# Will this change to a Trainium2 kernel pass its check?

The kernel runs 3 model parts in a row (w2v, aftf, olmo1) on the 8 cores of one Trainium2 chip. It is written with Tile and Bass and kept as a source tree under src/, which a build step joins into one file. The check builds it, runs it in the instruction-level simulator with the race detector on, and compares the outputs with a reference. The source before the change passes.

## The change

~~~diff
--- a/src/aftf/own.py
+++ b/src/aftf/own.py
@@ -26,7 +26,7 @@
         for block in self.w_o:
             block.done()
         return first
-    def second_norm(self):
+    def second_norm(self, fill):
         cols, wide = self.env.cols, [P, KT, OWN]
         load = tables.switch(self.env, tables.LOGEXP)
         self.norm.mean()
--- a/src/aftf/plan.py
+++ b/src/aftf/plan.py
@@ -13,47 +13,53 @@
         env = self.env
         env.cols.load(env, env.hold, 7, "rest", VECTORS + more_vectors, env.nc.sync)
         self.near = Near(env, side)
-    def enter(self, x, space, land):
+    def enter(self, x, space, land, w2v):
         env, self.x, self.space = self.env, x, space
         load = tables.switch(env, tables.LOGEXP)
         norm = own.first_norm(env, space, x)
         h = space.tile([P, KT, OWN], BF16, "aftf_h")
         self.mixed = space.tile([P, TOKENS], BF16, "aftf_mix")
         norm.mean()
-        norm.variance(load, then=tables.GELU)
+        w2v.turn_next()
+        norm.variance(load)
+        w2v.root()
+        tables.switch(env, tables.GELU)
         own.gather_norm(env, norm, h, land)
+        w2v.norm_rest()
         self.features = Features(env, space.over(), self.weights, land, self.near.turned)
     def keys(self):
         self.features.keys()
         self.env.stream.more(2, self.features.first)
         return self.features.first
-    def mix(self, land):
+    def mix(self, land, fill):
         f = self.features
         f.values()
         f.turn_keys()
+        fill(1)
         f.denominator()
         f.gates()
         f.turn_values()
+        fill(1)
         f.mix(self.mixed[:])
         self.env.links.scatter([(land[:], self.mixed[:])], "R p (S a) -> S p R a")
     def project(self, land):
         self.own = own.Own(self.env, self.space.over(), self.x, self.weights.w_o, land)
-        self.env.stream.more(2, self.own.project())
-    def second_norm(self, land):
-        self.own.second_norm()
+        self.env.stream.more(3, self.own.project())
+    def second_norm(self, land, fill):
+        self.own.second_norm(fill)
         self.env.links.gather_halves(land, self.own.h)
         self.shared = SharedMlp(self.env, self.own.space.over(), self.weights, land, self.env.cols["aftf_b_mup"])
     def mlp(self, land, fold, rest):
         env, m = self.env, self.shared
         m.biases()
-        fold.step(18)
-        env.stream.more(3, m.up())
-        fold.step(4)
+        fold.step(8)
+        env.stream.more(4, m.up())
+        fold.step(8)
         m.down()
         m.send(land)
         rest()
-        fold.step(20)
+        fold.step(24)
         y = env.hold.tile([P, KT, OWN], BF16, "y1")
-        env.stream.more(1, m.add_up(land, self.own.z, y))
+        env.stream.more(2, m.add_up(land, self.own.z, y))
         return y
 
--- a/src/common/mlp.py
+++ b/src/common/mlp.py
@@ -13,9 +13,9 @@
     return loads
 class Pass:
     LEAD = 2
-    def __init__(self, env, blocks, h, b_up, acc, banks, space, js=range(HID // BLOCK), cols=slice(None), release=True):
+    def __init__(self, env, blocks, h, b_up, acc, banks, space, js=range(HID // BLOCK), cols=slice(None), release=True, opens=True):
         n = cols.stop - cols.start
-        self.env, self.blocks, self.h, self.b_up, self.acc, self.cols, self.release = env, blocks, h, b_up, acc, cols, release
+        self.env, self.blocks, self.h, self.b_up, self.acc, self.cols, self.release, self.opens = env, blocks, h, b_up, acc, cols, release, opens
         self.tiles, self.at = [j * TILES + i for j in js for i in range(TILES)], 0
         name = f"mlp{cols.start}_{self.tiles[0]}"
         self.new_ups = lambda: [env.arena.bank(b, [P, n], F32, f"{name}_up{b}") for b in banks]
@@ -57,7 +57,7 @@
         self.touched += [self.blocks[2 * j + 1].slot, hid, *self.acc.held]
         wait(nc.tensor, self.act, self.gelu_at.get(n))
         for m in range(KT):
-            start = t == 0 and self.acc.opens_bank(m)
+            start = self.opens and t == 0 and self.acc.opens_bank(m)
             w = self.blocks[2 * j + 1].view[:, i, m * P : (m + 1) * P]
             last = nc.tensor.matmul(self.acc[m][:, self.cols], w, hid[:], start=start, stop=t == HID_TILES - 1, skip_group_check=True)
         self.pe.up(last)
--- a/src/common/norm.py
+++ b/src/common/norm.py
@@ -27,46 +27,50 @@
         names, self.taken = self.taken, []
         return {t: (minus[:, i : i + 1], rstd[:, i : i + 1]) for i, t in enumerate(names)}
 class FeatureNorm:
-    def __init__(self, env, space, bank, z, zb, eps, name, gain=None, bias=None):
+    def __init__(self, env, space, bank, z, zb, eps, name, gain=None, bias=None, kept=None):
         self.env, self.z, self.zb, self.eps, self.n, self.gain, self.bias = env, z, zb, eps, z.shape[2], gain, bias
-        wide = [P, KT, self.n]
+        kept, wide = kept or space, [P, KT, self.n]
         parts = 2 if self.n > P else 1
         self.parts = [slice(i * KT // parts, (i + 1) * KT // parts) for i in range(parts)]
-        self.c = space.tile(wide, F32, f"{name}_centred")
-        self.cg = self.c if gain is None else space.tile(wide, F32, f"{name}_gained")
+        self.c = kept.tile(wide, F32, f"{name}_centred")
         self.sq = space.tile(wide, BF16, f"{name}_square")
-        self.rstd = space.tile([P, self.n], F32, f"{name}_rstd")
+        self.rstd = kept.tile([P, self.n], F32, f"{name}_rstd")
         self.stat = lambda what: env.arena.bank(bank, [P, self.n], F32, f"{name}_{what}")
     def _average(self, x, what):
         out = self.stat(what)
         for k in range(KT):
             self.env.nc.tensor.matmul(out[:], self.env.consts.mean[:], x[:, k, :], start=k == 0, stop=k == KT - 1)
         return out
-    def _spread(self, row):
-        return row.unsqueeze(1).broadcast_to([P, KT // len(self.parts), self.n])
+    def _columns(self, column, half):
+        return column[:, half].unsqueeze(2).broadcast_to([P, KT // len(self.parts), self.n])
     def mean(self):
         nc, mean = self.env.nc, self._average(self.zb, "mean")
+        row = mean[:].unsqueeze(1).broadcast_to([P, KT // len(self.parts), self.n])
         for half in self.parts:
-            nc.vector.tensor_tensor(self.c[:, half, :], self.z[:, half, :], self._spread(mean[:]), ALU.subtract)
+            nc.vector.tensor_tensor(self.c[:, half, :], self.z[:, half, :], row, ALU.subtract)
             nc.scalar.activation(self.sq[:, half, :], self.c[:, half, :], ACT.Square)
+    def gained(self):
         for half in self.parts if self.gain is not None else ():
-            g = self.gain[:, half].unsqueeze(2).broadcast_to([P, KT // len(self.parts), self.n])
-            nc.vector.tensor_tensor(self.cg[:, half, :], self.c[:, half, :], g, ALU.mult)
-    def variance(self, load=None, then=None):
-        var = self._average(self.sq, "var")
-        first, last = inverse_std(self.env, self.rstd[:], var[:], self.eps)
+            self.env.nc.vector.tensor_tensor(self.c[:, half, :], self.c[:, half, :], self._columns(self.gain, half), ALU.mult)
+    def spread(self):
+        self.var = self._average(self.sq, "var")
+    def root(self, load=None, then=None):
+        first, last = inverse_std(self.env, self.rstd[:], self.var[:], self.eps)
         if load is not None:
             keep_behind(self.env, first, load)
         return tables.switch(self.env, then, behind=last) if then else None
+    def variance(self, load=None, then=None):
+        self.spread()
+        self.gained()
+        return self.root(load, then)
     def finish(self, out):
-        nc = self.env.nc
+        nc, row = self.env.nc, self.rstd[:].unsqueeze(1).broadcast_to([P, KT // len(self.parts), self.n])
         for half in self.parts:
-            nc.vector.tensor_tensor(out[:, half, :], self.cg[:, half, :], self._spread(self.rstd[:]), ALU.mult)
-        for k in range(KT if self.bias is not None else 0):
-            if k < KT // 2:
-                nc.scalar.activation(out[:, k, :], out[:, k, :], ACT.Identity, bias=self.bias[:, k : k + 1])
-            else:
-                nc.vector.tensor_scalar(out[:, k, :], out[:, k, :], self.bias[:, k : k + 1], None, ALU.add)
+            product = out if self.bias is None else self.c
+            last = nc.vector.tensor_tensor(product[:, half, :], self.c[:, half, :], row, ALU.mult)
+        for half in self.parts if self.bias is not None else ():
+            last = nc.vector.tensor_tensor(out[:, half, :], self.c[:, half, :], self._columns(self.bias, half), ALU.add)
+        return last
 def bias_through(env, bank, weights, shift, own, out, name):
     tiles = out.shape[1]
     ps = env.arena.bank(bank, [P, tiles], F32, f"{name}_ps")
--- a/src/common/project.py
+++ b/src/common/project.py
@@ -13,9 +13,9 @@
             m = slice(i * self.per, min((i + 1) * self.per, KT))
             if m.start < KT:
                 fn(bank[:, : m.stop - m.start, :], m)
-def project(env, acc, weights, act):
+def project(env, acc, weights, act, ms=range(KT)):
     first = None
-    for m in range(KT):
+    for m in ms:
         for k in range(KT):
             mm = env.nc.tensor.matmul(acc[m], weights(k)[:, m * P : (m + 1) * P], act(k), start=k == 0, stop=k == KT - 1)
             first = first or mm
--- a/src/olmo1/glu.py
+++ b/src/olmo1/glu.py
@@ -27,12 +27,12 @@
                 self._silu(i)
                 self._mult(i)
         return start
-    def rest(self):
+    def rest(self, tiles):
         env, nc = self.env, self.env.nc
         pe, act, dve = (env.counters[n] for n in ("pe", "act", "dve"))
         silu_at, mult_at = {}, {}
         with section(env, "glu", pe, act, dve) as done:
-            for i in range(2, HID_TILES):
+            for i in tiles:
                 wait(nc.tensor, act, silu_at.get(i - 2))
                 gate = pe.up(self._products(i, 0)[-1])
                 wait(nc.tensor, dve, mult_at.get(i - 2))
@@ -48,7 +48,7 @@
             free(done, pe, [*self.unit, *self.sides[0], *self.sides[1]])
             free(done, act, [*self.sides[0], *self.silus])
             free(done, dve, [*self.sides[1], *self.silus, self.hid])
-        for block in self.blocks:
+        for block in self.blocks[: tiles.stop]:
             block.done()
         return self.hid
 class Down:
--- a/src/olmo1/plan.py
+++ b/src/olmo1/plan.py
@@ -1,7 +1,7 @@
 from src.common.base import BF16, D, P
 from src.common.rows import to_rows
 from src.olmo1 import entry, finish, glu
-from src.olmo1.config import OWN, ROW_TILES, WIDTH
+from src.olmo1.config import HID_TILES, OWN, ROW_TILES, WIDTH
 from src.olmo1.fold import Fold
 from src.olmo1.loads import Weights, loads
 from src.w2v.config import NEXT_BYTES_AT, REST_BYTES
@@ -16,10 +16,8 @@
         entry.norm_gather(self.env, self.space, y1, land)
         self.rows = to_rows(self.env, self.space, 4, y1[:], OWN, "y1", copies=2)
     def hidden(self, land):
-        self.fold.step(10)
         self.products = glu.Hidden(self.env, self.space, self.weights.glu, land)
         first = self.products.first()
-        self.fold.step(12)
         self.env.stream.resume(first)
         return first
     def send_rows(self, lands, behind):
@@ -27,7 +25,9 @@
         parts = lands.y1.rearrange("(r t) d -> r t d", t=OWN)
         return self.env.links.to_first([(lambda r: parts[r], self.rows[:, 0:D])], behind)
     def first_half(self):
-        self.hid = self.products.rest()
+        for i in range(2, HID_TILES, 2):
+            self.fold.step(8)
+            self.hid = self.products.rest(range(i, i + 2))
         self.parts = [self.space.tile([P, WIDTH], BF16, f"part{t}") for t in range(ROW_TILES)]
         self.down = glu.Down(self.env, self.weights.down, self.hid)
         return self.down.first(self.parts[0])
--- a/src/schedule.py
+++ b/src/schedule.py
@@ -33,20 +33,19 @@
             aftf.near.exponentials()
             w2v.project(lands.mix)
             w2v.mlp()
-            aftf.enter(w2v.next_tokens(), w2v.space.over(), lands.h1)
-            w2v.fill(8)
-            w2v.turn_next()
+            aftf.enter(w2v.next_tokens(), w2v.space.over(), lands.h1, w2v)
+            w2v.fill(6)
             aftf.near.turn()
             aftf.features.biases()
             odd_sent = w2v.send_next(y0, aftf.keys())
-            aftf.mix(lands.mix1)
+            aftf.mix(lands.mix1, w2v.fill)
             env.links.arrive(odd_sent, [y0])
             w2v.fill(6)
             aftf.project(lands.mix1)
         with session(env, SecondLands(env, y0), 12) as lands:
             fold = olmo1.start_fold(aftf.own.space)
-            aftf.second_norm(lands.h2)
-            w2v.fill(8)
+            aftf.second_norm(lands.h2, w2v.fill)
+            w2v.fill(11)
             y1 = aftf.mlp(lands.share, fold, w2v.finish)
             olmo1.enter(y1, lands.unit)
             first = olmo1.hidden(lands.unit)
--- a/src/w2v/config.py
+++ b/src/w2v/config.py
@@ -17,6 +17,5 @@
 HEAD_ROWS = 1024
 REST_BYTES = 2 * 2048
 NEXT_BYTES_AT = 34 * 1024
-FULL = 2
 VECTORS = ["w2v_b_o", "w2v_g_m", "w2v_b_m", "w2v_b_up", "w2v_b_down"]
 
--- a/src/w2v/own.py
+++ b/src/w2v/own.py
@@ -1,7 +1,7 @@
 import concourse.bass as bass
-from src.common import tables
 from src.common.base import ALU, BF16, D, F32, KT, P
 from src.common.norm import FeatureNorm
+from src.common.order import wait_for
 from src.common.project import Accumulators, project
 from src.common.rows import from_rows
 from src.w2v.config import EPS, EVEN, HEAD_ROWS, ODD, OWN, TAIL
@@ -22,23 +22,23 @@
     for parity, at in ((0, TAIL), (1, TAIL + EVEN)):
         nc.vector.tensor_tensor(out[:, :, at : at + EVEN], ps[:, :, parity::2], b.unsqueeze(2).broadcast_to([P, KT, EVEN]), ALU.add)
     return out
-def out_project(env, w_o, own, res, z, zb):
-    nc = env.nc
-    acc = Accumulators(env, (0, 1, 2), OWN, "w2v_o_ps")
-    first = project(env, acc, lambda k: w_o[k // 4].view[:, k % 4, :], lambda k: own[:, k, :])
-    def add(ps, m):
-        nc.vector.tensor_tensor(z[:, m, :], ps, res[:, m, :], ALU.add)
-        nc.scalar.copy(zb[:, m, :], z[:, m, :])
-    acc.drain(add)
-    env.stream.resume(first)
-    for block in w_o:
-        block.done()
-def add_bias(env, z):
+class Part:
+    def __init__(self, env, w_o, mix, res, z, cols, banks, stat, space, kept, name):
+        n = cols.stop - cols.start
+        self.env, self.w_o, self.mix, self.z, self.res = env, w_o, mix, z[:, :, cols], res[:, :, cols]
+        self.cols, self.acc = cols, Accumulators(env, banks, n, f"{name}_o_ps")
+        self.zb = space.tile([P, KT, n], BF16, f"{name}_zb")
+        gain, bias = env.cols["w2v_g_m"], env.cols["w2v_b_m"]
+        self.norm = FeatureNorm(env, space, stat, self.z, self.zb, EPS, name, gain, bias, kept)
+    def project(self, ms=range(KT)):
+        return project(self.env, self.acc, lambda k: self.w_o[k // 4].view[:, k % 4, :], lambda k: self.mix[:, k, self.cols], ms)
+    def add(self):
+        nc = self.env.nc
+        self.acc.drain(lambda ps, m: nc.vector.tensor_tensor(self.z[:, m, :], ps, self.res[:, m, :], ALU.add))
+        nc.scalar.copy(self.zb[:], self.z)
+    def finish(self, h):
+        return self.norm.finish(h[:, :, self.cols])
+def add_bias(env, z, behind):
     bias = env.cols["w2v_b_down"]
-    env.nc.gpsimd.tensor_tensor(z[:], z[:], bias.unsqueeze(2).broadcast_to([P, KT, OWN]), ALU.add)
-def norm(env, space, z, zb, out):
-    fn = FeatureNorm(env, space, 3, z[:], zb, EPS, "w2v_fn", env.cols["w2v_g_m"], env.cols["w2v_b_m"])
-    fn.mean()
-    fn.variance(then=tables.GELU)
-    fn.finish(out)
+    wait_for(env, env.nc.gpsimd.tensor_tensor(z[:], z[:], bias.unsqueeze(2).broadcast_to([P, KT, OWN]), ALU.add), behind)
 
--- a/src/w2v/plan.py
+++ b/src/w2v/plan.py
@@ -1,12 +1,12 @@
+from src.common import tables
 from src.common.base import BF16, F32, KT, P
 from src.common.mlp import Pass
 from src.common.project import Accumulators
 from src.aftf.config import W2V_BYTES
 from src.w2v import output, own
 from src.w2v.attend import attend
-from src.w2v.config import FULL, NEXT, NEXT_BYTES_AT, OWN, REST, REST_BYTES, VECTORS
+from src.w2v.config import NEXT, NEXT_BYTES_AT, OWN, REST, REST_BYTES, VECTORS
 from src.w2v.loads import Weights, loads
-BLOCKS = 8
 ACC_BANKS = (5, 6, 7)
 class W2v:
     def __init__(self, env):
@@ -17,32 +17,52 @@
         def small_loads():
             env.cols.load(env, env.hold, 6, "w2v", VECTORS, env.nc.sync)
             more_loads()
-            self.rows = own.load_rows(env, side)
+            self.side = side.sub(4096)
+            self.rows = own.load_rows(env, self.side.over())
         attend(env, small_loads, land)
         env.cols.turn(env, "w2v")
     def project(self, land):
-        env, self.space = self.env, self.env.arena.space("work")
+        env, w_o, self.space = self.env, self.weights.w_o, self.env.arena.space("work")
         self.z = self.space.tile([P, KT, OWN], F32, "w2v_z")
         self.h = self.space.tile([P, KT, OWN], BF16, "w2v_h2")
         self.hids = [self.space.sub(1024) for _ in range(2)]
         scratch = self.space.over()
         assert scratch.at - env.arena.base["work"] == W2V_BYTES
-        zb = scratch.tile([P, KT, OWN], BF16, "w2v_zb")
         res = own.residual(env, scratch, *self.rows)
-        own.out_project(env, self.weights.w_o, land, res, self.z, zb)
-        self.hids.insert(0, scratch.sub(1536))
-        own.norm(env, scratch, self.z, zb, self.h)
+        ahead = own.Part(env, w_o, land, res, self.z, NEXT, (0,), 3, scratch, None, "w2v_next")
+        self.behind = own.Part(env, w_o, land, res, self.z, REST, (1, 2), 4, scratch, self.side.over(), "w2v_rest")
+        first = ahead.project()
+        ahead.add()
+        self.behind.project(range(0, KT // 2))
+        ahead.norm.mean()
+        self.behind.project(range(KT // 2, KT))
+        env.stream.resume(first)
+        for block in w_o:
+            block.done()
+        env.stream.pause()
+        ahead.norm.variance(then=tables.GELU)
+        self.normed = ahead.finish(self.h)
     def mlp(self):
         env, b_up = self.env, (self.env.cols.tiles["w2v"], self.env.cols["w2v_b_up"])
         self.acc = Accumulators(env, ACC_BANKS, OWN, "w2v_acc")
-        def part(js, cols, banks, i, release):
-            return Pass(env, self.weights.mlp, self.h, b_up, self.acc, banks, self.hids[i], js, cols, release)
-        part(range(0, FULL), slice(0, OWN), (0, 1, 2), 0, True).run()
-        own.add_bias(env, self.z)
-        part(range(FULL, BLOCKS), NEXT, (0, 1, 2), 1, False).run()
-        env.stream.pause()
-        self.rest = part(range(FULL, BLOCKS), REST, (0, 1), 2, True)
+        def part(cols, banks, i, ahead):
+            return Pass(env, self.weights.mlp, self.h, b_up, self.acc, banks, self.hids[i], cols=cols, release=not ahead, opens=ahead)
+        ahead, norm = part(NEXT, (0, 3), 0, True), self.behind.norm
+        ahead.step(4)
+        self.behind.add()
+        ahead.step(4)
+        norm.mean()
+        ahead.step(4)
+        norm.spread()
+        norm.gained()
+        own.add_bias(env, self.z, self.normed)
+        ahead.run()
+        self.rest = part(REST, (0, 1), 1, False)
         output.add_up(env, self.acc, self.z, self.y, NEXT)
+    def root(self):
+        self.behind.norm.root()
+    def norm_rest(self):
+        self.behind.finish(self.h)
     def next_tokens(self):
         return self.y[:, :, NEXT]
     def fill(self, count):
~~~

## Review

The change splits the w2v norm into NEXT and REST parts, moves fills, and shifts stream and tile space. Which files make up src, so that memory, stream and table code can be located?

~~~text
$ wc -l src/*
    1 src/NAME
    8 src/aftf/config.py
   63 src/aftf/features.py
    8 src/aftf/loads.py
   60 src/aftf/mlp.py
   25 src/aftf/near.py
   35 src/aftf/own.py
   58 src/aftf/plan.py
  206 src/build.py
   57 src/common/arena.py
   16 src/common/base.py
   28 src/common/columns.py
   14 src/common/consts.py
   15 src/common/env.py
   59 src/common/exchange.py
   24 src/common/lands.py
   68 src/common/mlp.py
   76 src/common/norm.py
   13 src/common/order.py
   22 src/common/project.py
   18 src/common/routes.py
   15 src/common/rows.py
   23 src/common/section.py
   11 src/common/shards.py
   61 src/common/stream.py
    6 src/common/tables.py
    7 src/common/warm.py
    6 src/main.py
   12 src/olmo1/config.py
   12 src/olmo1/entry.py
   20 src/olmo1/finish.py
   14 src/olmo1/fold.py
   82 src/olmo1/glu.py
   13 src/olmo1/loads.py
   40 src/olmo1/plan.py
   58 src/schedule.py
   77 src/w2v/attend.py
   21 src/w2v/config.py
   38 src/w2v/entry.py
    8 src/w2v/loads.py
   35 src/w2v/maxima.py
   52 src/w2v/mixing.py
   17 src/w2v/output.py
   43 src/w2v/own.py
   59 src/w2v/plan.py
   95 src/w2v/qkv.py
 1699 total
~~~

The listing shows 46 files, with src/common/arena.py holding the memory spaces. How do space, sub, over and bank place tiles?

~~~text
$ cat -n src/common/arena.py | sed -n '1,57p'
1	from math import prod
2	from concourse import mybir
3	from src.common.base import KIB
4	SLOT_BYTES = 8 * KIB
5	SLOTS = 17
6	ZONES = dict(hold=11 * KIB, lands=24 * KIB + 512, work=36 * KIB, ring=SLOTS * SLOT_BYTES)
7	SIDE = 12 * KIB
8	LIMIT = 207 * KIB + 768
9	ALIGN = 32
10	BANK_BYTES = 2 * KIB
11	class Arena:
12	    def __init__(self, stack, tc):
13	        assert sum(ZONES.values()) <= LIMIT, sum(ZONES.values())
14	        self.sbuf = stack.enter_context(tc.sbuf_pool(name="arena", bufs=1))
15	        self.psum = stack.enter_context(tc.psum_pool(name="banks", bufs=1))
16	        self.base, at = {}, 0
17	        for name, size in ZONES.items():
18	            self.base[name] = at
19	            at += size
20	    @staticmethod
21	    def base_of_slot(n):
22	        return n * SLOT_BYTES
23	    def space(self, zone, skip=0, size=None):
24	        end = self.base[zone] + (ZONES[zone] if size is None else skip + size)
25	        assert end <= self.base[zone] + ZONES[zone]
26	        return Space(self, zone, self.base[zone] + skip, end)
27	    def bank(self, number, shape, dtype, name):
28	        assert number * BANK_BYTES + prod(shape[1:]) * mybir.dt.size(dtype) <= 8 * BANK_BYTES
29	        return self.psum.tile(shape, dtype, name=name, offset=number * BANK_BYTES)
30	    def banks(self, numbers, shape, dtype, name):
31	        return Turns(lambda i: self.bank(numbers[i % len(numbers)], shape, dtype, name))
32	class Turns:
33	    def __init__(self, make):
34	        self.make, self.count = make, 0
35	    def __call__(self):
36	        self.count += 1
37	        return self.make(self.count - 1)
38	class Space:
39	    def __init__(self, arena, zone, at, end):
40	        self.arena, self.zone, self.at, self.end = arena, zone, at, end
41	    def _take(self, shape, dtype):
42	        at, size = self.at, prod(shape[1:]) * mybir.dt.size(dtype)
43	        self.at += -(-size // ALIGN) * ALIGN
44	        assert self.at <= self.end, f"{self.zone}: {self.at - self.end} bytes too many"
45	        return at
46	    def tile(self, shape, dtype, name):
47	        return self.arena.sbuf.tile(shape, dtype, name=name, offset=self._take(shape, dtype))
48	    def turns(self, n, shape, dtype, name):
49	        places = [self._take(shape, dtype) for _ in range(n)]
50	        return Turns(lambda i: self.arena.sbuf.tile(shape, dtype, name=name, offset=places[i % n]))
51	    def sub(self, size):
52	        at = self.at
53	        self.at += -(-size // ALIGN) * ALIGN
54	        assert self.at <= self.end
55	        return Space(self.arena, self.zone, at, self.at)
56	    def over(self):
57	        return Space(self.arena, self.zone, self.at, self.end)
~~~

Alongside the arena, the schedule fixes the order of the phases it calls. In which order do w2v, aftf and olmo1 run before the change, and which sessions enclose them?

~~~text
$ cat -n src/schedule.py | sed -n '1,58p'
1	from contextlib import ExitStack
2	from src.aftf.plan import Aftf
3	from src.common.arena import SIDE, SLOTS, Arena
4	from src.common.base import BF16, D, ENG, P
5	from src.common.columns import Columns
6	from src.common.consts import Consts
7	from src.common.env import Env
8	from src.common.exchange import session
9	from src.common.lands import FirstLands, SecondLands
10	from src.common.section import Counter
11	from src.common.stream import SLOT, Stream
12	from src.olmo1 import config as olmo1_config
13	from src.olmo1.plan import Olmo1
14	from src.w2v.plan import W2v
15	def begin(stack, tc, ins, outs):
16	    env = Env(tc, tc.nc, ins, outs)
17	    env.arena = Arena(stack, tc)
18	    env.hold = env.arena.space("hold")
19	    stack.enter_context(tc.manual_schedule(engines={ENG.PE, ENG.SP, ENG.Activation, ENG.DVE}))
20	    env.consts, env.cols = Consts(env), Columns()
21	    env.counters = {engine: Counter(env, engine) for engine in ("pe", "act", "dve")}
22	    env.stream = Stream(env, env.arena.space("ring").turns(SLOTS, [P, SLOT], BF16, "slot"))
23	    return env
24	def run(tc, ins, outs):
25	    with ExitStack() as stack:
26	        env = begin(stack, tc, ins, outs)
27	        w2v, aftf, olmo1 = W2v(env), Aftf(env), Olmo1(env)
28	        y0 = env.nc.dram_tensor("land_y0", [1280, D], BF16)[:, :]
29	        with session(env, FirstLands(env, y0), 4) as lands:
30	            side = env.arena.space("lands", skip=SIDE)
31	            w2v.attend(lands.mix, side, lambda: aftf.small_loads(side, olmo1_config.VECTORS))
32	            env.cols.turn(env, "rest")
33	            aftf.near.exponentials()
34	            w2v.project(lands.mix)
35	            w2v.mlp()
36	            aftf.enter(w2v.next_tokens(), w2v.space.over(), lands.h1)
37	            w2v.fill(8)
38	            w2v.turn_next()
39	            aftf.near.turn()
40	            aftf.features.biases()
41	            odd_sent = w2v.send_next(y0, aftf.keys())
42	            aftf.mix(lands.mix1)
43	            env.links.arrive(odd_sent, [y0])
44	            w2v.fill(6)
45	            aftf.project(lands.mix1)
46	        with session(env, SecondLands(env, y0), 12) as lands:
47	            fold = olmo1.start_fold(aftf.own.space)
48	            aftf.second_norm(lands.h2)
49	            w2v.fill(8)
50	            y1 = aftf.mlp(lands.share, fold, w2v.finish)
51	            olmo1.enter(y1, lands.unit)
52	            first = olmo1.hidden(lands.unit)
53	            rest_sent = w2v.send_rest(y0, first)
54	            y1_sent = olmo1.send_rows(lands, first)
55	            last = olmo1.first_half()
56	            env.links.store(outs[0][:, :], y0, rest_sent, behind=last)
57	            env.links.store(outs[1][:, :], lands.y1, y1_sent, behind=last)
58	            olmo1.second_half(lands)
~~~

The schedule showed aftf.enter taking w2v.space.over() while w2v tiles may still live. How does src/aftf/plan.py order norm, table switch, gather and stream loads before the change, in lines 1 to 58?

~~~text
$ cat -n src/aftf/plan.py | sed -n '1,58p'
1	from src.common import tables
2	from src.common.base import BF16, KT, P
3	from src.aftf import own
4	from src.aftf.config import OWN, TOKENS, VECTORS
5	from src.aftf.features import Features
6	from src.aftf.loads import Weights, loads
7	from src.aftf.mlp import SharedMlp
8	from src.aftf.near import Near
9	class Aftf:
10	    def __init__(self, env):
11	        self.env, self.weights = env, Weights(env.stream.plan(loads(env.ins)))
12	    def small_loads(self, side, more_vectors):
13	        env = self.env
14	        env.cols.load(env, env.hold, 7, "rest", VECTORS + more_vectors, env.nc.sync)
15	        self.near = Near(env, side)
16	    def enter(self, x, space, land):
17	        env, self.x, self.space = self.env, x, space
18	        load = tables.switch(env, tables.LOGEXP)
19	        norm = own.first_norm(env, space, x)
20	        h = space.tile([P, KT, OWN], BF16, "aftf_h")
21	        self.mixed = space.tile([P, TOKENS], BF16, "aftf_mix")
22	        norm.mean()
23	        norm.variance(load, then=tables.GELU)
24	        own.gather_norm(env, norm, h, land)
25	        self.features = Features(env, space.over(), self.weights, land, self.near.turned)
26	    def keys(self):
27	        self.features.keys()
28	        self.env.stream.more(2, self.features.first)
29	        return self.features.first
30	    def mix(self, land):
31	        f = self.features
32	        f.values()
33	        f.turn_keys()
34	        f.denominator()
35	        f.gates()
36	        f.turn_values()
37	        f.mix(self.mixed[:])
38	        self.env.links.scatter([(land[:], self.mixed[:])], "R p (S a) -> S p R a")
39	    def project(self, land):
40	        self.own = own.Own(self.env, self.space.over(), self.x, self.weights.w_o, land)
41	        self.env.stream.more(2, self.own.project())
42	    def second_norm(self, land):
43	        self.own.second_norm()
44	        self.env.links.gather_halves(land, self.own.h)
45	        self.shared = SharedMlp(self.env, self.own.space.over(), self.weights, land, self.env.cols["aftf_b_mup"])
46	    def mlp(self, land, fold, rest):
47	        env, m = self.env, self.shared
48	        m.biases()
49	        fold.step(18)
50	        env.stream.more(3, m.up())
51	        fold.step(4)
52	        m.down()
53	        m.send(land)
54	        rest()
55	        fold.step(20)
56	        y = env.hold.tile([P, KT, OWN], BF16, "y1")
57	        env.stream.more(1, m.add_up(land, self.own.z, y))
58	        return y
~~~

The change keeps the REST centred and rstd tiles in the side space of the lands zone. Which land tiles does src/common/lands.py place there, and at which offsets?

~~~text
$ cat -n src/common/lands.py | sed -n '1,24p'
1	from src.common.base import BF16, CORES, D, KT, P
2	def halves(space, name):
3	    return [space.tile([P, CORES, KT // 2, 64], BF16, f"{name}{i}") for i in range(2)]
4	class FirstLands:
5	    def __init__(self, env, y0):
6	        space = env.arena.space("lands")
7	        self.mix = space.tile([P, CORES, 160], BF16, "land_mix")
8	        self.h1 = space.tile([P, CORES, KT, 64], BF16, "land_h1")
9	        self.mix1 = space.tile([P, CORES, 64], BF16, "land_mix1")
10	        self.y0 = y0
11	    def all(self):
12	        return [*(t[:] for t in (self.mix, self.h1, self.mix1)), self.y0]
13	class SecondLands:
14	    def __init__(self, env, y0):
15	        nc, space = env.nc, env.arena.space("lands")
16	        self.h2 = halves(space, "land_h2")
17	        self.share = [space.tile([P, CORES, KT // 2 * 64], BF16, f"land_part{i}") for i in range(2)]
18	        self.unit = halves(space, "land_unit")
19	        self.y2 = [t[:].rearrange("p r k t -> p r (k t)") for t in self.h2]
20	        self.y0 = y0
21	        self.y1 = nc.dram_tensor("land_y1", [512, D], BF16)[:, :]
22	        self.res = nc.dram_tensor("land_res", [512, 256], BF16)[:, :]
23	    def all(self):
24	        return [*(t[:] for t in (*self.h2, *self.unit, *self.share)), self.y0, self.y1, self.res]
~~~

Side starts at 12288, above the last FirstLands byte 11776 (2560 plus 8192 plus 1024), so REST norm bytes avoid those lands. FeatureNorm leaves var in its stat bank until root in the changed code, with bank 4 for REST. The change calls turn_next before root, so turn_next must not need the bank that holds var. Which banks do turn_next and turn_rest use in src/w2v/output.py?

~~~text
$ cat -n src/w2v/output.py | sed -n '1,17p'
1	from src.common.base import ALU
2	from src.common.rows import to_rows
3	from src.w2v.config import EVEN, HEAD_ROWS, NEXT, ODD, REST, TAIL
4	def add_up(env, acc, z, y, cols):
5	    acc.drain(lambda ps, m: env.nc.vector.tensor_tensor(y[:, m, cols], ps[:, :, cols], z[:, m, cols], ALU.add))
6	def turn_next(env, space, y):
7	    return to_rows(env, space, 2, y[:, :, NEXT], ODD, "y0_odd")
8	def turn_rest(env, space, y):
9	    return to_rows(env, space, 6, y[:, :, TAIL : REST.stop], EVEN, "y0_even"), to_rows(env, space, 7, y[:, :, 0:TAIL], TAIL, "y0_tail")
10	def _heads(land):
11	    return land[0:HEAD_ROWS, :].rearrange("(r t two) d -> two r t d", two=2, t=EVEN)
12	def send_next(env, rows, land, behind):
13	    return env.links.to_first([(lambda r: _heads(land)[1, r], rows[:])], behind)
14	def send_rest(env, rows, land, behind):
15	    even, tail = rows
16	    tails = land[HEAD_ROWS:, :].rearrange("(r t) d -> r t d", t=TAIL)
17	    return env.links.to_first([(lambda r: _heads(land)[0, r], even[:]), (lambda r: tails[r], tail[:])], behind)
~~~

turn_next uses bank 2, not var's bank 4. How does src/aftf/own.py place and use the tiles of its norms in lines 1 to 35?

~~~text
$ cat -n src/aftf/own.py | sed -n '1,35p'
1	from src.common import tables
2	from src.common.base import ALU, BF16, F32, KT, P
3	from src.common.norm import FeatureNorm
4	from src.common.project import Accumulators, project
5	from src.aftf.config import EPS, OWN
6	def first_norm(env, space, x):
7	    return FeatureNorm(env, space, 3, x, x, EPS, "aftf_fn", env.cols["aftf_g_a"])
8	def gather_norm(env, norm, h, land):
9	    norm.finish(h)
10	    env.links.gather([(land[:].rearrange("p r k t -> p r (k t)"), h[:].rearrange("p k t -> p (k t)"))], "R p f -> S p R f")
11	class Own:
12	    def __init__(self, env, space, x, w_o, mix):
13	        self.env, self.space, self.w_o, self.own = env, space, w_o, mix
14	        wide = [P, KT, OWN]
15	        self.res, self.z = space.tile(wide, F32, "aftf_res"), space.tile(wide, F32, "aftf_z")
16	        self.zb, self.h = space.tile(wide, BF16, "aftf_zb"), space.tile(wide, BF16, "aftf_h2")
17	        env.nc.gpsimd.tensor_tensor(self.res[:], x, env.cols["aftf_b_o"].unsqueeze(2).broadcast_to(wide), ALU.add)
18	        cols = env.cols
19	        self.norm = FeatureNorm(env, space, 4, self.z[:], self.zb, EPS, "aftf_fn2", cols["aftf_g_m"])
20	    def project(self):
21	        nc = self.env.nc
22	        acc = Accumulators(self.env, (3,), OWN, "aftf_o_ps")
23	        first = project(self.env, acc, lambda k: self.w_o[k // 4].view[:, k % 4, :], lambda k: self.own[:, k, :])
24	        acc.drain(lambda ps, m: nc.vector.tensor_tensor(self.z[:, m, :], ps, self.res[:, m, :], ALU.add))
25	        nc.scalar.copy(self.zb[:], self.z[:])
26	        for block in self.w_o:
27	            block.done()
28	        return first
29	    def second_norm(self):
30	        cols, wide = self.env.cols, [P, KT, OWN]
31	        load = tables.switch(self.env, tables.LOGEXP)
32	        self.norm.mean()
33	        self.norm.variance(load, then=tables.GELU)
34	        self.norm.finish(self.h)
35	        self.env.nc.gpsimd.tensor_tensor(self.z[:], self.z[:], cols["aftf_b_mdown"].unsqueeze(2).broadcast_to(wide), ALU.add)
~~~

Which lines across src create a Space, take a sub or over, or name a bank, so that overlaps in work, hold and lands can be added up?

~~~text
$ grep -rnE 'W2V_BYTES|KIB =|KT =|D = |\.over\(\)|\.sub\(|arena\.space|\.bank\(|banks\(|from_rows\(|to_rows\(|bias_through\(' src
src/olmo1/config.py:5:HID = 1024
src/olmo1/plan.py:15:        self.space = self.env.arena.space("work", skip=REST_BYTES, size=NEXT_BYTES_AT - REST_BYTES)
src/olmo1/plan.py:17:        self.rows = to_rows(self.env, self.space, 4, y1[:], OWN, "y1", copies=2)
src/olmo1/finish.py:11:    ps = env.arena.bank(4 + t, [P, OUT], F32, "share_ps")
src/olmo1/glu.py:9:        self.sides = [[env.arena.bank(2 * side + i, [P, TOKENS], F32, f"glu_ps{side}{i}") for i in range(2)] for side in range(2)]
src/olmo1/glu.py:63:    def _banks(self, t):
src/olmo1/glu.py:64:        return [self.env.arena.bank(4 * (1 - t) + c, [P, BANK], F32, "down_ps") for c in range(WIDTH // BANK)]
src/olmo1/glu.py:67:        for c, ps in enumerate(self._banks(0)):
src/olmo1/glu.py:73:        env, nc, banks = self.env, self.env.nc, self._banks(1)
src/schedule.py:18:    env.hold = env.arena.space("hold")
src/schedule.py:22:    env.stream = Stream(env, env.arena.space("ring").turns(SLOTS, [P, SLOT], BF16, "slot"))
src/schedule.py:30:            side = env.arena.space("lands", skip=SIDE)
src/schedule.py:36:            aftf.enter(w2v.next_tokens(), w2v.space.over(), lands.h1)
src/common/norm.py:39:        self.stat = lambda what: env.arena.bank(bank, [P, self.n], F32, f"{name}_{what}")
src/common/norm.py:70:def bias_through(env, bank, weights, shift, own, out, name):
src/common/norm.py:72:    ps = env.arena.bank(bank, [P, tiles], F32, f"{name}_ps")
src/common/warm.py:5:    ps = env.arena.bank(bank, [P, BANK], F32, "warm_ps")
src/common/base.py:5:D = 1024
src/common/base.py:6:KT = D // P
src/common/base.py:16:KIB = 1024
src/common/arena.py:30:    def banks(self, numbers, shape, dtype, name):
src/common/arena.py:31:        return Turns(lambda i: self.bank(numbers[i % len(numbers)], shape, dtype, name))
src/common/mlp.py:4:HID = 4096
src/common/mlp.py:15:    LEAD = 2
src/common/mlp.py:21:        self.new_ups = lambda: [env.arena.bank(b, [P, n], F32, f"{name}_up{b}") for b in banks]
src/common/lands.py:6:        space = env.arena.space("lands")
src/common/lands.py:15:        nc, space = env.nc, env.arena.space("lands")
src/common/project.py:6:        self.held = [env.arena.bank(b, [P, self.per, n], F32, f"{name}{i}") for i, b in enumerate(numbers)]
src/common/rows.py:2:def to_rows(env, space, bank, y, tokens, name, copies=1):
src/common/rows.py:4:    ps = env.arena.bank(bank, [tokens, KT, P], BF16, f"{name}_ps")
src/common/rows.py:11:def from_rows(env, bank, x, tokens, name):
src/common/rows.py:12:    ps = env.arena.bank(bank, [P, KT, tokens], BF16, f"{name}_ps")
src/common/columns.py:21:        ps = env.arena.bank(bank, [P, total], BF16, f"turn_{group}")
src/aftf/config.py:7:W2V_BYTES = 9728
src/aftf/near.py:22:            ps = self.env.arena.bank(3 + r % 2, [P, TILES, P], BF16, "near_turn")
src/aftf/mlp.py:4:from src.aftf.config import HID_TILES, OWN, TOKENS, W2V_BYTES
src/aftf/mlp.py:9:        work = env.arena.space("work", skip=W2V_BYTES)
src/aftf/mlp.py:11:        self.ups = [env.arena.bank(i, [P, TOKENS], F32, f"aftf_up_ps{i}") for i in range(HID_TILES)]
src/aftf/mlp.py:17:        bias_through(env, 4, lambda i, k: up[:, k, i * P : (i + 1) * P], shift, self.b_up, self.bias[:], "aftf_up_bias")
src/aftf/mlp.py:33:        banks = [env.arena.bank(b, [P, TOKENS], F32, f"aftf_down_ps{b}") for b in range(HID_TILES)]
(81 lines in all)
~~~

The bank grep showed aftf/mlp.py placing its space at work plus W2V_BYTES and using banks from 0 up. Which tiles and banks there could meet the fold space, which now starts lower without the gained tile?

~~~text
$ cat -n src/aftf/mlp.py | sed -n '1,60p'
1	from src.common.base import ACT, ALU, BF16, CORES, F32, KT, P
2	from src.common.norm import bias_through
3	from src.common.section import free, section, wait
4	from src.aftf.config import HID_TILES, OWN, TOKENS, W2V_BYTES
5	class SharedMlp:
6	    def __init__(self, env, space, weights, h, b_up):
7	        self.env, self.weights, self.h, self.b_up = env, weights, h, b_up
8	        self.hid = space.tile([P, HID_TILES, TOKENS], BF16, "aftf_hid")
9	        work = env.arena.space("work", skip=W2V_BYTES)
10	        self.parts = [work.tile([P, CORES, KT // 2, OWN], BF16, f"aftf_part{i}") for i in range(2)]
11	        self.ups = [env.arena.bank(i, [P, TOKENS], F32, f"aftf_up_ps{i}") for i in range(HID_TILES)]
12	    def biases(self):
13	        env, up = self.env, self.weights.up.view
14	        shift = env.hold.tile([P, KT], BF16, "aftf_shift_m")
15	        env.nc.vector.tensor_copy(shift[:], env.cols["aftf_b_m"])
16	        self.bias = env.hold.tile([P, HID_TILES], F32, "aftf_up_bias")
17	        bias_through(env, 4, lambda i, k: up[:, k, i * P : (i + 1) * P], shift, self.b_up, self.bias[:], "aftf_up_bias")
18	    def up(self):
19	        nc, up, first = self.env.nc, self.weights.up.view, None
20	        for half in range(2):
21	            for i, ps in enumerate(self.ups):
22	                for k in range(half * KT // 2, (half + 1) * KT // 2):
23	                    act = self.h[half][:, :, k % (KT // 2), :]
24	                    mm = nc.tensor.matmul(ps[:], up[:, k, i * P : (i + 1) * P], act, start=k == 0, stop=k == KT - 1, skip_group_check=True)
25	                    first = first or mm
26	                if half:
27	                    nc.scalar.activation(self.hid[:, i, :], ps[:], ACT.Gelu_apprx_tanh, bias=self.bias[:, i : i + 1])
28	        self.weights.up.done()
29	        return first
30	    def down(self):
31	        env, nc, weights = self.env, self.env.nc, self.weights.down
32	        pe, act = env.counters["pe"], env.counters["act"]
33	        banks = [env.arena.bank(b, [P, TOKENS], F32, f"aftf_down_ps{b}") for b in range(HID_TILES)]
34	        emptied = {}
35	        with section(env, "aftf_down", pe, act) as done:
36	            for m in range(KT):
37	                ps, (half, at) = banks[m % len(banks)], divmod(m, KT // 2)
38	                wait(nc.tensor, act, emptied.get(m - len(banks)))
39	                for i in range(HID_TILES):
40	                    w = weights.view[:, i, m * P : (m + 1) * P]
41	                    last = nc.tensor.matmul(ps[:], w, self.hid[:, i, :], start=i == 0, stop=i == HID_TILES - 1)
42	                wait(nc.scalar, pe, pe.up(last))
43	                copy = nc.scalar.copy(self.parts[half][:, :, at, :], ps[:].rearrange("p (s t) -> p s t", t=OWN))
44	                emptied[m] = act.up(copy)
45	                if at == KT // 2 - 1:
46	                    free(done, act, [self.parts[half]])
47	            free(done, pe, [self.hid, weights.slot, *banks])
48	            free(done, act, banks)
49	        weights.done()
50	    def send(self, lands):
51	        flat = "p s m t -> p s (m t)"
52	        self.env.links.scatter([(land[:], part[:].rearrange(flat)) for land, part in zip(lands, self.parts)], "R p S a -> S p R a")
53	    def add_up(self, lands, z, y):
54	        nc, ps, first = self.env.nc, self.env.arena.bank(4, [P, 2, KT // 2 * OWN], F32, "aftf_sum_ps"), None
55	        for half, land in enumerate(lands):
56	            for r in range(CORES):
57	                mm = nc.tensor.matmul(ps[:, half], self.env.consts.identity[:], land[:, r, :], start=r == 0, stop=r == CORES - 1)
58	                first = first or mm
59	        nc.vector.tensor_tensor(y[:].rearrange("p m t -> p (m t)"), ps[:].rearrange("p h c -> p (h c)"), z[:].rearrange("p m t -> p (m t)"), ALU.add)
60	        return first
~~~

New hazard: without cg, aftf_z likely reaches bytes of aftf_part1. The previous lines left aftf's TOKENS and OWN unprinted, and the sum of tile bytes depends on them. What do src/aftf/config.py and the constants elsewhere give for TOKENS, OWN, HID_TILES, CORES, P and W2V_BYTES?

~~~text
$ grep -rnE '^(TOKENS|OWN|HID_TILES|HID|CORES|P|BANK|PAIR|TILES|W2V_BYTES)\b.*=|^P, |SENDERS =' src
src/olmo1/config.py:2:TOKENS = 256
src/olmo1/config.py:5:HID = 1024
src/olmo1/config.py:6:HID_TILES = HID // P
src/olmo1/config.py:7:OWN = 64
src/olmo1/config.py:8:SENDERS = TOKENS // OWN
src/olmo1/config.py:11:PAIR = 2 * P
src/common/base.py:3:P = 128
src/common/base.py:4:CORES = 8
src/common/base.py:15:BANK = 512
src/common/mlp.py:4:HID = 4096
src/common/mlp.py:6:TILES = BLOCK // P
src/common/mlp.py:7:HID_TILES = HID // P
src/aftf/config.py:2:TOKENS = 512
src/aftf/config.py:3:TILES = TOKENS // P
src/aftf/config.py:4:OWN = 64
src/aftf/config.py:6:HID_TILES = 4
src/aftf/config.py:7:W2V_BYTES = 9728
src/w2v/config.py:2:TOKENS = 1280
src/w2v/config.py:3:TILES = TOKENS // P
src/w2v/config.py:14:OWN = TAIL + EVEN + ODD
~~~

The sizes printed (P 128, KT 8, OWN 64, CORES 8, TOKENS 512, W2V_BYTES 9728) support the sum. What do the docs say of tiles with an offset whose bytes overlap, and of a tile used after a later one took its bytes?

~~~text
$ grep -rnE '(tile|pool).*(offset|overlap|same bytes|deadlock|release[sd]? )' docs
(library or docs, not printed)
~~~

The grep in docs pointed to programming-models/02-tile.md, lines 48 to 62, on tile offsets and the wait for a first write on shared bytes. Does an older tile that is read after that write count among the users waited for?

~~~text
$ cat -n docs/trainium-docs/programming-models/02-tile.md | sed -n '44,66p'
(library or docs, not printed)
~~~

02-tile.md line 48 says that the first write of a tile placed by offset is held until the last use of those written before it on shared bytes, so aftf_part1 waits on aftf_z. Does the check on the changed kernel report that cycle?

## Verdict

1. The change removes the gained tile of FeatureNorm: 8*64*4 = 2048 bytes in aftf's first norm. The aftf tiles taken after it in the same chain of spaces move down; W2V_BYTES stays 9728, and so does the place of the parts.
2. Before: 9728 + 2048 + 2048 + 1024 + 256 + 1024 + 1024 = 17152 for Own; aftf_res to 19200, aftf_z above. SharedMlp (aftf/mlp.py 9-10) places two parts of 8*4*64*2 = 4096 at 9728, ending at 17920: clear of aftf_z.
3. Now Own starts at 15104, aftf_res ends at 17152, aftf_z covers 17152-19200. aftf_part1 covers 13824-17920, sharing 768 bytes with aftf_z.
4. aftf_z lives on: add_up (line 59) reads it after down wrote the parts (line 43) and send scattered them. Per 02-tile.md line 48 the part's first write waits for the last use of aftf_z; that use follows the sums of the scattered parts. This cycle weighs most: the build likely stops with a deadlock.
5. PSUM: REST variance holds bank 4; turn_next uses 2, first_norm 3, REST Pass 0 and 1: closed.
6. The centred and rstd tiles of the REST norm, kept in lands, start above 12288; FirstLands end at 11776: closed.
7. Fold tiles against later olmo1 tiles, and Near's size, were not read: open, weighed lower.

Forecast: deadlock.

## The check

~~~text
tile_stack_w2v_aftf_olmo1.py: 44 modules, 1566 lines
E   concourse.bass_interp.DeadlockException: Deadlock detected!
E   Tile aftf_part1_2939 (needed by I-6192, InstRemoteWaitInc from src/common/section.py:14) is waiting for a slot of tag 'offset=50176 bytes=4096 bufs=1 align_bytes=32' of pool 'arena' (bufs=1); live tiles on the bytes of that tag's free slots: aftf_z_2809.
E   If tiles on the same bytes must be live at the same time, give one of them other bytes, for example with offset= or a larger ring window.
Core 0 deadlocked waiting for tile slot aftf_part1_2939 (space=SB, bytes=524288, tag=Some("offset=50176 bytes=4096 bufs=1 align_bytes=32_arena_95")) in I-6192
(cores stuck: [0]; every core's waits and its program are in check.log)
1 failed
~~~

## Finding the cause

The check reports the cycle: aftf_part1 waits on the live aftf_z, at offset 50176. Fold tiles now begin 4096 bytes lower and run between olmo1 tiles, which is still open. Which tiles does src/olmo1/entry.py take from its work space?

~~~text
$ cat -n src/olmo1/entry.py | sed -n '1,12p'
1	from src.common import tables
2	from src.common.base import BF16, KT, P
3	from src.common.norm import FeatureNorm
4	from src.olmo1.config import EPS, OWN, SENDERS
5	def norm_gather(env, space, y1, land):
6	    unit = space.tile([P, KT, OWN], BF16, "olmo_unit")
7	    norm = FeatureNorm(env, space, 3, y1[:], y1, EPS, "olmo_fn")
8	    load = tables.switch(env, tables.LOGEXP)
9	    norm.mean()
10	    norm.variance(load, then=tables.SILU)
11	    norm.finish(unit[:])
12	    env.links.gather_halves(land, unit, SENDERS)
~~~

The entry lines join the sum of bytes taken from work plus 4096. Which further tiles does finish.residual in src/olmo1/finish.py take?

~~~text
$ cat -n src/olmo1/finish.py | sed -n '1,20p'
1	from src.common.base import ALU, BF16, CORES, F32, P
2	from src.olmo1.config import OUT, ROW_TILES, TOKENS
3	def residual(env, space, land, rows, behind):
4	    env.links.scatter([(land, rows[:])], "R t (S c) -> S (R t) c", behind)
5	    res = space.tile([P, ROW_TILES, OUT], BF16, "olmo_res")
6	    return res, env.nc.sync.dma_start(res[:], land[0:TOKENS, :].rearrange("(t p) c -> p t c", p=P))
7	def send_share(env, land, part, t, behind):
8	    env.links.scatter([(land.share[t][:], part[:])], "R p (S c) -> S p R c", behind)
9	def add_shares(env, land, res, t):
10	    nc = env.nc
11	    ps = env.arena.bank(4 + t, [P, OUT], F32, "share_ps")
12	    for r in range(CORES):
13	        nc.tensor.matmul(ps[:], env.consts.identity[:], land.share[t][:, r, :], start=r == 0, stop=r == CORES - 1)
14	    own = land.y2[t][:, 0, :]
15	    nc.vector.tensor_tensor(own, ps[:], res[:, t, :], ALU.add)
16	    return env.links.to_first([(lambda r: land.y2[t][:, r, :] if r else None, own)])
17	def store(env, land, sent, t):
18	    env.links.arrive(sent, [land.y2[t]])
19	    dst = env.outs[2][t * P : (t + 1) * P, :].rearrange("p (r c) -> p r c", c=OUT)
20	    env.nc.sync.dma_start(dst, land.y2[t])
~~~

The finish lines join the same sum, which still lacks the rows tile. How many bytes does to_rows in src/common/rows.py take with copies of two?

~~~text
$ cat -n src/common/rows.py | sed -n '1,15p'
1	from src.common.base import BF16, D, KT, P
2	def to_rows(env, space, bank, y, tokens, name, copies=1):
3	    nc = env.nc
4	    ps = env.arena.bank(bank, [tokens, KT, P], BF16, f"{name}_ps")
5	    for k in range(KT):
6	        nc.tensor.transpose(ps[:, k, :], y[:, k, :], env.consts.identity[:])
7	    out = space.tile([tokens, copies * D], BF16, f"{name}_rows")
8	    for i in range(copies):
9	        nc.scalar.copy(out[:, i * D : (i + 1) * D], ps[:].rearrange("t k p -> t (k p)"))
10	    return out
11	def from_rows(env, bank, x, tokens, name):
12	    ps = env.arena.bank(bank, [P, KT, tokens], BF16, f"{name}_ps")
13	    for k in range(KT):
14	        env.nc.tensor.transpose(ps[:, k, :], x[:, k * P : (k + 1) * P], env.consts.identity[:tokens, :tokens])
15	    return ps
~~~

The rows lines add 4096 bytes to the sum for olmo1. What do lines 10 to 35 of src/aftf/own.py hold now, in particular the two lines that place aftf_res, aftf_z, aftf_zb and aftf_h2?

~~~text
$ cat -n src/aftf/own.py | sed -n '10,35p'
10	    env.links.gather([(land[:].rearrange("p r k t -> p r (k t)"), h[:].rearrange("p k t -> p (k t)"))], "R p f -> S p R f")
11	class Own:
12	    def __init__(self, env, space, x, w_o, mix):
13	        self.env, self.space, self.w_o, self.own = env, space, w_o, mix
14	        wide = [P, KT, OWN]
15	        self.res, self.z = space.tile(wide, F32, "aftf_res"), space.tile(wide, F32, "aftf_z")
16	        self.zb, self.h = space.tile(wide, BF16, "aftf_zb"), space.tile(wide, BF16, "aftf_h2")
17	        env.nc.gpsimd.tensor_tensor(self.res[:], x, env.cols["aftf_b_o"].unsqueeze(2).broadcast_to(wide), ALU.add)
18	        cols = env.cols
19	        self.norm = FeatureNorm(env, space, 4, self.z[:], self.zb, EPS, "aftf_fn2", cols["aftf_g_m"])
20	    def project(self):
21	        nc = self.env.nc
22	        acc = Accumulators(self.env, (3,), OWN, "aftf_o_ps")
23	        first = project(self.env, acc, lambda k: self.w_o[k // 4].view[:, k % 4, :], lambda k: self.own[:, k, :])
24	        acc.drain(lambda ps, m: nc.vector.tensor_tensor(self.z[:, m, :], ps, self.res[:, m, :], ALU.add))
25	        nc.scalar.copy(self.zb[:], self.z[:])
26	        for block in self.w_o:
27	            block.done()
28	        return first
29	    def second_norm(self, fill):
30	        cols, wide = self.env.cols, [P, KT, OWN]
31	        load = tables.switch(self.env, tables.LOGEXP)
32	        self.norm.mean()
33	        self.norm.variance(load, then=tables.GELU)
34	        self.norm.finish(self.h)
35	        self.env.nc.gpsimd.tensor_tensor(self.z[:], self.z[:], cols["aftf_b_mdown"].unsqueeze(2).broadcast_to(wide), ALU.add)
~~~

aftf/own.py lines 15 and 16 place aftf_res, aftf_z, aftf_zb and aftf_h2 in that order. Olmo1's tiles up to olmo_res end at 4096 + 1024 + 2048 + 1024 + 256 + 4096 + 4096 + 2048 + 1024 = 19712, below fold at 24576. Does placing aftf_zb before aftf_z cure the cycle?

The message names aftf_part1 waiting for its slot at offset 50176 while aftf_z is live. The change to src/common/norm.py drops the gained tile, so aftf's first norm takes 2048 bytes less, and Own starts at work byte 15104, not 17152. Line 15 of src/aftf/own.py then puts aftf_z at 17152 to 19200, while src/aftf/mlp.py lines 9 and 10 put aftf_part1 at 13824 to 17920. The part's first write, in down, waits for the last use of aftf_z, which is add_up at line 59 of src/aftf/mlp.py; add_up follows the scatter of the parts, so neither can go first. With aftf_zb placed between, aftf_z starts at 18176, above the parts, and of Own's tiles only aftf_res and aftf_zb, both finished with before the parts are written, share their bytes.

~~~diff
--- a/src/aftf/own.py
+++ b/src/aftf/own.py
@@ -12,8 +12,8 @@
     def __init__(self, env, space, x, w_o, mix):
         self.env, self.space, self.w_o, self.own = env, space, w_o, mix
         wide = [P, KT, OWN]
-        self.res, self.z = space.tile(wide, F32, "aftf_res"), space.tile(wide, F32, "aftf_z")
-        self.zb, self.h = space.tile(wide, BF16, "aftf_zb"), space.tile(wide, BF16, "aftf_h2")
+        self.res, self.zb = space.tile(wide, F32, "aftf_res"), space.tile(wide, BF16, "aftf_zb")
+        self.z, self.h = space.tile(wide, F32, "aftf_z"), space.tile(wide, BF16, "aftf_h2")
         env.nc.gpsimd.tensor_tensor(self.res[:], x, env.cols["aftf_b_o"].unsqueeze(2).broadcast_to(wide), ALU.add)
         cols = env.cols
         self.norm = FeatureNorm(env, space, 4, self.z[:], self.zb, EPS, "aftf_fn2", cols["aftf_g_m"])
~~~

The build likely gets past aftf_part1, because aftf_z now covers 18176 to 20224 and the parts end at 17920. The total of Own's bytes is the same, so fold and the hidden tile stay where they are, and the check likely passes.

~~~text
tile_stack_w2v_aftf_olmo1.py: 44 modules, 1566 lines
Relative error of output 0 in the simulator: 3.322e-03
Relative error of output 1 in the simulator: 4.330e-03
Relative error of output 2 in the simulator: 5.382e-03
1 passed
~~~

## Why

The change to src/common/norm.py dropped the gained tile, 2048 bytes in aftf's first norm, so Own in src/aftf/own.py started at work byte 15104 instead of 17152. That put aftf_z at 17152 to 19200, while src/aftf/mlp.py places aftf_part1 at 13824 to 17920. The write of aftf_part1 in down needed bytes whose tile, aftf_z, is read later by add_up, after the parts are scattered. Tile's scheduler stopped the build, naming aftf_part1 as waiting and aftf_z as live. Placing aftf_zb before aftf_z, the one edit between the two runs, moved aftf_z to 18176, and the check passed. In these versions, the build held where aftf_z, still to be read after the parts are written, began above their end at 17920, and failed where it began below.

Read before the verdict: src/common/arena.py:1-57, src/schedule.py:1-58, src/aftf/plan.py:1-58, src/common/lands.py:1-24, src/w2v/output.py:1-17, src/aftf/own.py:1-35, src/aftf/mlp.py:1-60, docs/trainium-docs/programming-models/02-tile.md:44-66.
